# Will this change to a Trainium2 kernel pass its check?

The kernel runs 3 model parts in a row (aimv2, helium, llama1b) on the 8 cores of one Trainium2 chip. It is written with Tile and Bass and kept as a source tree under src/, which a build step joins into one file. The check builds it, runs it in the instruction-level simulator with the race detector on, and compares the outputs with a reference. The source before the change passes.

## The change

~~~diff
--- a/src/common/stream.py
+++ b/src/common/stream.py
@@ -1,5 +1,5 @@
 RING = 12
-WINDOW = 4
+WINDOW = 3
 class Stream:
     def __init__(self, tc):
         self.tc, self.nc = tc, tc.nc
--- a/src/helium/loads.py
+++ b/src/helium/loads.py
@@ -6,12 +6,12 @@
     w, first = ((b.wqkv, 0), (b.wtwin, 1024))[half]
     for c, n, name in ((0, HEADS * P, "helium_w_q"), (HEADS * P, P, "helium_w_k"), (HEADS * P + P, P, "helium_w_v")):
         src = ins[name][first : first + 1024, :].rearrange("(k p) c -> p k c", p=P)
-        loads += pieces(w, w[:, :, c : c + n], src, 1024 // n)
+        loads.append((w, w[:, :, c : c + n], src))
     if half:
         for raw, name in ((b.cosn, "helium_cos"), (b.sinn, "helium_sin")):
             loads.append((raw, raw[:], ins[name][:, :].rearrange("(t p) c -> p t c", p=P)))
     k.stream.load("load_helium", loads, after=after)
 def load_back(k, b, after):
     src = k.ins["helium_w_o"][:, :].rearrange("(k p) c -> p k c", p=P)
-    k.stream.load("load_helium_o", pieces(b.wo, b.wo[:], src, 4), after=after)
+    k.stream.load("load_helium_o", pieces(b.wo, b.wo[:], src, 8), after=after)
 
--- a/src/llama1b/loads.py
+++ b/src/llama1b/loads.py
@@ -4,17 +4,17 @@
 def load_cache(k, c, which, after):
     tensor, name = {"k": (c.kc, "llama1b_k_past"), "v": (c.vc, "llama1b_v_past")}[which]
     src = k.ins[name][:, 0, :, :].rearrange("b (p t) e -> p b t e", p=P)
-    k.stream.load("load_cache", pieces(tensor, tensor[:], src, 4), after=after)
+    k.stream.load("load_cache", pieces(tensor, tensor[:], src, 8), after=after)
 def load_front(k, c, after):
     ins, loads = k.ins, []
     for first, n, name in ((0, HEADS * HEAD, "q"), (HEADS * HEAD, HEAD, "k"), ((HEADS + 1) * HEAD, HEAD, "v")):
         src = ins[f"llama1b_w_{name}"][:, :].rearrange("(k p) c -> p k c", p=P)
         for w, tiles in ((c.wqkv[0], slice(0, FIRST)), (c.wqkv[1], slice(FIRST, KT))):
-            loads += pieces(w, w[:, :, first : first + n], src[:, tiles, :], 1280 // n)
+            loads.append((w, w[:, :, first : first + n], src[:, tiles, :]))
     for raw, name in ((c.cosn, "cos"), (c.sinn, "sin")):
         loads.append((raw, raw[:], ins[f"llama1b_{name}"][0:1, :].to_broadcast([SEQS, 32])))
     k.stream.load("load_llama1b", loads, after=after)
 def load_back(k, c, after):
     src = k.ins["llama1b_w_o"][:, :].rearrange("(k p) c -> p k c", p=P)
-    k.stream.load("load_llama1b_o", pieces(c.wo, c.wo[:], src, 4), after=after)
+    k.stream.load("load_llama1b_o", pieces(c.wo, c.wo[:], src, 8), after=after)
 
~~~

## Review

Nothing has been read yet; the change sets WINDOW from 4 to 3 and alters how the helium and llama1b loads are split. What do RING and WINDOW govern in src/common/stream.py, and which semaphores and waits does Stream.load use?

~~~text
$ cat -n src/common/stream.py | sed -n '1,80p'
1	RING = 12
2	WINDOW = 4
3	class Stream:
4	    def __init__(self, tc):
5	        self.tc, self.nc = tc, tc.nc
6	        self.ring = [tc.alloc_semaphore(f"load{i}") for i in range(RING)]
7	        self.total = [0] * RING
8	        self.next = 0
9	    def load(self, name, loads, queue="sync", after=()):
10	        done, count, engine, window = {}, {}, getattr(self.nc, queue), WINDOW if after else 0
11	        with self.tc.tile_critical(name=name, done=done):
12	            if after:
13	                engine.keepalive_nop([engine.lower_ap(t[:]) for t in after])
14	                done[self.ring[self.next % RING], 16] = [t[:] for t in after]
15	            listed = {(self.next + j) % RING for j in range(len(loads))}
16	            for tensor, dst, src in loads:
17	                i, behind = self.next % RING, (self.next - window) % RING
18	                if window:
19	                    engine.wait_ge(self.ring[behind], count.get(behind, 0 if behind in listed else self.total[behind]))
20	                self.next += 1
21	                count[i] = count.get(i, 0) + 16
22	                self.total[i] += 16
23	                engine.dma_start(dst, src).then_inc(self.ring[i], 16)
24	                done.setdefault((self.ring[i], count[i]), []).append(tensor[:])
25	def pieces(tensor, dst, src, step):
26	    n = dst.shape[1]
27	    return [(tensor, dst[:, i : min(i + step, n)], src[:, i : min(i + step, n)]) for i in range(0, n, step)]
~~~

RING is 12 semaphores; WINDOW sets, in a call with a non-empty after, how far behind a queued load waits, through count, listed or total at line 19, and done uses counts relative to the block. The hazards in view are the wait value at line 19 against increments, and semaphore reuse. The Stream code uses tile_critical with done and keepalive_nop. Which pages in docs describe their rules for semaphore counts and clears?

~~~text
$ grep -rnE 'tile_critical|keepalive_nop|done=' docs
(library or docs, not printed)
~~~

In docs the grep pointed to programming-models/02-tile.md lines 118 to 170. What are the rules for done, for value bases and for DMAs that a section does not wait for?

~~~text
$ cat -n docs/trainium-docs/programming-models/02-tile.md | sed -n '116,172p'
(library or docs, not printed)
~~~

An overview of the source tree is still missing. Which files lie in src, so that the order of layers can be followed?

~~~text
$ wc -l src/*
    1 src/NAME
   51 src/aimv2/attention.py
   11 src/aimv2/config.py
   26 src/aimv2/fold.py
   27 src/aimv2/loads.py
   22 src/aimv2/mlp_down.py
   84 src/aimv2/mlp_up.py
   42 src/aimv2/norm.py
   65 src/aimv2/plan.py
   18 src/aimv2/project.py
   39 src/aimv2/qkv.py
  206 src/build.py
   39 src/common/arena.py
   53 src/common/consts.py
   28 src/common/core.py
   41 src/common/exchange.py
   24 src/common/gains.py
   45 src/common/lanes.py
   15 src/common/matmul.py
   14 src/common/norms.py
   24 src/common/places.py
   21 src/common/play.py
    9 src/common/softmax.py
   27 src/common/stream.py
   11 src/common/types.py
    7 src/common/warm.py
   51 src/helium/attention.py
   12 src/helium/config.py
   16 src/helium/loads.py
   43 src/helium/norm.py
   44 src/helium/plan.py
   20 src/helium/project.py
   54 src/helium/qkv.py
   17 src/helium/weights.py
   22 src/llama1b/cache.py
   12 src/llama1b/config.py
   37 src/llama1b/enter.py
   19 src/llama1b/loads.py
   50 src/llama1b/mix.py
   21 src/llama1b/outputs.py
   51 src/llama1b/plan.py
   14 src/llama1b/project.py
   41 src/llama1b/qkv.py
   57 src/llama1b/scores.py
   14 src/main.py
  121 src/schedule.py
 1666 total
~~~

The docs page showed that counts of a listed semaphore start at the section entry and that Tile adds the entry count to body waits. Hazard A: line 19 on an unlisted semaphore uses the absolute total. Hazard B: section order. In which order does schedule.py issue the loads?

~~~text
$ cat -n src/schedule.py | sed -n '1,80p'
1	from contextlib import ExitStack
2	from src.aimv2 import attention as a_att
3	from src.aimv2 import fold as a_fold
4	from src.aimv2 import loads as a_loads
5	from src.aimv2 import mlp_down as a_down
6	from src.aimv2 import mlp_up as a_up
7	from src.aimv2 import norm as a_norm
8	from src.aimv2 import plan as a_plan
9	from src.aimv2 import project as a_project
10	from src.aimv2 import qkv as a_qkv
11	from src.common import arena, consts, exchange, gains
12	from src.common.core import Core
13	from src.common.play import CUT, play
14	from src.common.warm import warm
15	from src.helium import attention as h_att
16	from src.helium import loads as h_loads
17	from src.helium import norm as h_norm
18	from src.helium import plan as h_plan
19	from src.helium import project as h_project
20	from src.helium import qkv as h_qkv
21	from src.helium import weights as h_weights
22	from src.llama1b import cache as l_cache
23	from src.llama1b import enter as l_enter
24	from src.llama1b import loads as l_loads
25	from src.llama1b import mix as l_mix
26	from src.llama1b import outputs as l_outputs
27	from src.llama1b import plan as l_plan
28	from src.llama1b import project as l_project
29	from src.llama1b import qkv as l_qkv
30	from src.llama1b import scores as l_scores
31	def run(tc, ins, outs):
32	    with ExitStack() as stack:
33	        k = Core(tc, ins, outs, stack)
34	        k.pid = k.nc.gpsimd.partition_id()
35	        a = a_plan.Plan(k.arena)
36	        b = h_plan.Plan(k.arena, a.receive_end)
37	        c = l_plan.Plan(k.arena, b.work_end, b.receive_end)
38	        k.gains = gains.Gains(k.arena, k.consts.end, arena.CONSTS_END)
39	        k.own_slot = (k.nc.vector.partition_id() % 4) * 2
40	        with exchange.opened(tc, a.received + b.received + c.received, 32) as k.exchange, tc.manual_schedule():
41	            play(k, "enter", enter(k, a, b, c))
42	            play(k, "aimv2", aimv2(k, a, b, c))
43	            play(k, "helium", helium(k, a, b, c))
44	def enter(k, a, b, c):
45	    act, dve = k.act, k.dve
46	    return [
47	        (a_loads.load_entry, a),
48	        (consts.first,),
49	        CUT,
50	        (warm, 7, 5), (gains.turn, 7, 1),
51	        CUT,
52	        (a_norm.squares, a, 0, act), (a_norm.squares, a, 1, dve), (a_norm.squares, a, 2, act), (a_norm.squares, a, 3, act),
53	        (a_norm.roots, a, 0, (0,)), (a_norm.scale, a, 0), (a_norm.roots, a, 2, (2, 3)),
54	        (warm, 7, 10), (a_norm.turn, a, 0), (a_norm.copy, a, 0, dve), (warm, 7, 1), (a_norm.turn, a, 1), (a_norm.copy, a, 1, act),
55	        (a_norm.scale, a, 2), (a_qkv.gains, a, dve, range(2)),
56	        (warm, 7, 3), (a_norm.turn, a, 2), (a_norm.copy, a, 2, act), (a_norm.turn, a, 3), (a_norm.copy, a, 3, dve), (warm, 7, 2),
57	        (a_loads.load_rest, a),
58	        (h_loads.load_front, b, 0, []),
59	        (a_qkv.gains, a, act, (2, 3)), (a_qkv.gains, a, dve, range(4, 8)),
60	        (a_qkv.products, a),
61	        (a_qkv.copies, a),
62	        CUT,
63	        (consts.rest,),
64	        CUT,
65	    ]
66	def aimv2(k, a, b, c):
67	    t1, t2, t3, t0 = 1, 2, 3, 0
68	    s, e, w, m, m_send = a_att.scores, a_att.exponents, a_att.weights, a_att.mix, a_att.send
69	    on_dve, on_act = (lambda t: (a_att.copy, a, t, k.dve)), (lambda t: (a_att.copy, a, t, k.act))
70	    o, o_send = a_project.run, a_project.send
71	    gain = lambda lane, w, tiles: (a_up.gains, a, lane, w, tiles)
72	    u, sums, roots, act, turn, down, sq = a_up.products, a_up.sums, a_up.roots, a_up.activate, a_up.turn, a_down.run, a_up.squares
73	    return [
74	        (s, a, t1), (s, a, t2), (s, a, t3), (s, a, t0), (e, a, t1), (e, a, t2), (warm, 4, 2), (w, a, t1), (e, a, t3), (warm, 5, 2),
75	        on_dve(t1), (m, a, t1), (m_send, a, t1), (w, a, t2), (warm, 6, 1), on_act(t2), (e, a, t0), (m, a, t2), (m_send, a, t2),
76	        (w, a, t3), (warm, 5, 2), on_dve(t3), (m, a, t3), (m_send, a, t3), (w, a, t0), (warm, 6, 1), on_act(t0),
77	        (warm, 4, 5), (o, a, t1), (o_send, a, t1), gain(k.dve, a.wg, range(3)), (m, a, t0), (m_send, a, t0), (o, a, t2), (o_send, a, t2),
78	        gain(k.dve, a.wg, range(3, 8)), gain(k.act, a.wu, range(2)), (o, a, t3), (o_send, a, t3),
79	        gain(k.dve, a.wu, range(4, 8)), gain(k.act, a.wu, range(2, 4)),
80	        CUT, (gains.turn, 7, 2), CUT, (warm, 4, 3),
~~~

The rest of the schedule is needed for the same order. Which load calls stand in lines 81 to 121?

~~~text
$ cat -n src/schedule.py | sed -n '81,121p'
81	        (sq, a, t1, k.dve), (h_loads.load_front, b, 1, [a.sq[1]]), (h_loads.load_back, b, [a.sq[1]]),
82	        (u, a, t1, 0), (sums, a, t1), (roots, a, t1), (u, a, t1, 1), (act, a, t1), (o, a, t0), (o_send, a, t0),
83	        (sq, a, t2, k.dve), (u, a, t2, 0), (sums, a, t2), (roots, a, t2), (turn, a, t1), (warm, 2, 1),
84	        (down, a, t1), (a_down.send, a, t1), (u, a, t2, 1), (act, a, t2), (sq, a, t3, k.act), (h_weights.add_up, b, (0, 1)),
85	        (u, a, t3, 0), (sums, a, t3), (roots, a, t3), (turn, a, t2), (down, a, t2), (a_down.send, a, t2),
86	        (a_fold.run, a, t1), (a_fold.send, a, t1), (h_weights.add_up, b, range(2, 8)),
87	        (u, a, t3, 1), (sq, a, t0, k.act), (h_weights.angles, b), (act, a, t3), (u, a, t0, 0), (sums, a, t0), (roots, a, t0), (u, a, t0, 1),
88	    ]
89	def helium(k, a, b, c):
90	    u, act, turn, down, sq, sums, roots = a_up.products, a_up.activate, a_up.turn, a_down.run, a_up.squares, a_up.sums, a_up.roots
91	    t0, t3 = 0, 3
92	    def rotate(t):
93	        return [(h_norm.tables, b, t), (h_qkv.swap, b, t), (h_qkv.values, b, t), (h_qkv.rotate, b, t), (h_project.own_columns, a, b, t)]
94	    def mix(t):
95	        return [(h_att.mix, b, t, 0), (h_att.mix, b, t, 1), (h_att.send, b, t)]
96	    def front(t):
97	        return [(h_norm.squares, a, b, t), (h_qkv.products, a, b, t, 0), (h_norm.sums, b, t), (h_norm.roots, b, t),
98	                (h_qkv.products, a, b, t, 1), (h_qkv.rounded, b, t)]
99	    scores, weights = h_att.scores, h_att.weights
100	    keys = l_cache.steps(k, c)
101	    return [
102	        *front(0)[:1], (l_loads.load_cache, c, "k", [b.sq[0]]), (l_loads.load_front, c, [b.sq[0]]), (l_loads.load_cache, c, "v", [b.sq[0]]),
103	        *front(0)[1:], (a_fold.run, a, 2), (a_fold.send, a, 2), (act, a, t0), *rotate(0), (turn, a, t3), (warm, 2, 1),
104	        (scores, b, 0, 0), (scores, b, 0, 1), (warm, 2, 2), (weights, b, 0, 0), (warm, 2, 1), (weights, b, 0, 1), (turn, a, t0), (warm, 2, 2), *mix(0),
105	        (down, a, t3), (a_down.send, a, t3), *front(1), (warm, 2, 2),
106	        (h_project.run, b, 0), (l_enter.pick, b, c), (l_enter.send, c), (down, a, t0), (a_down.send, a, t0),
107	        (a_fold.run, a, t3), (a_fold.send, a, t3), *rotate(1), keys[0], (scores, b, 1, 0), (scores, b, 1, 1), keys[1],
108	        (a_fold.rows, a, 1), (a_fold.rows, a, 2), (warm, 2, 2),
109	        (l_enter.gain, c), (l_loads.load_back, c, [c.xg]), (l_qkv.products, c, 0), (l_enter.sums, c), (l_enter.roots, c), (l_qkv.products, c, 1),
110	        (l_outputs.send_rows, a, 1, 2), (l_outputs.send_y1, b, 0),
111	        (weights, b, 1, 0), (weights, b, 1, 1), (l_qkv.tables, c), (l_qkv.rotate, c), *mix(1), *keys[2:], (a_fold.rows, a, 3),
112	        (l_outputs.store_y0, a, 1, 2), (l_outputs.store_y1, b, 0),
113	        (l_scores.spread, c), *front(2)[:4], (l_scores.scores, c), *front(2)[4:], (a_fold.run, a, t0), (a_fold.rows, a, t0),
114	        (l_scores.weights, c), (l_outputs.send_rows, a, 3, 0), (warm, 4, 3),
115	        (h_norm.tables, b, 2), (h_qkv.swap, b, 2), (h_qkv.values, b, 2), (l_mix.turn, c), (h_qkv.rotate, b, 2), (h_project.own_columns, a, b, 2),
116	        (warm, 4, 2), (l_mix.values, c), (l_mix.lift, c), (l_mix.send, c), (l_outputs.store_y0, a, 3, 0),
117	        (scores, b, 2, 0), (scores, b, 2, 1), (h_project.run, b, 1),
118	        (weights, b, 2, 0), (weights, b, 2, 1), (warm, 2, 1), *mix(2), (l_outputs.send_y1, b, 1), (warm, 2, 4),
119	        (l_project.run, b, c), (l_project.send, c), (warm, 2, 8), (h_project.run, b, 2), (l_outputs.send_last, b),
120	        (l_outputs.store_y1, b, 1), (l_outputs.store_y2, c), (l_outputs.store_last, b),
121	    ]
~~~

The schedule puts the loads in the order entry, rest, helium front 0, front 1, back, cache k, llama1b front, cache v, llama1b back. The aimv2 sections start the ring, so their number of loads sets its position. How many loads does each section in src/aimv2/loads.py hold, and which have an after argument?

~~~text
$ cat -n src/aimv2/loads.py | sed -n '1,27p'
1	from src.aimv2.config import TILES
2	from src.common import gains
3	from src.common.types import P, ds
4	def load_entry(k, p):
5	    ins, x = k.ins, k.ins["aimv2_x"]
6	    rows = [(p.x[t], p.x[t][:], x[t * P : (t + 1) * P, :]) for t in range(TILES)]
7	    first = gains.loads(k, k.gains.first, gains.FIRST)
8	    projections = []
9	    for part, w in enumerate((p.w1a, p.w1b)):
10	        for i, name in enumerate(("aimv2_w_q", "aimv2_w_k", "aimv2_w_v")):
11	            src = ins[name][part * 512 : part * 512 + 512, :].rearrange("(k p) c -> p k c", p=P)
12	            projections.append((w, w[:, :, i, :], src))
13	    k.stream.load("load_gains", first, queue="scalar")
14	    k.stream.load("load_entry", rows + projections)
15	def load_rest(k, p):
16	    ins = k.ins
17	    own = ins["aimv2_x"][:, ds(k.pid * P, P)].rearrange("(t p) c -> p t c", p=P)
18	    k.nc.gpsimd.dma_start(p.xs[:], own)
19	    down = ins["aimv2_w_down"]
20	    k.stream.load("load_mlp", [
21	        (p.wo, p.wo[:], ins["aimv2_w_o"][:, :].rearrange("(k p) c -> p k c", p=P)),
22	        (p.wg, p.wg[:], ins["aimv2_w_gate"][:, :].rearrange("(k p) c -> p k c", p=P)),
23	        (p.wu, p.wu[:], ins["aimv2_w_up"][:, :].rearrange("(k p) c -> p k c", p=P)),
24	        (p.wd, p.wd[:, 0:2, :], down[0 : 2 * P, :].rearrange("(k p) c -> p k c", p=P)),
25	        (p.wd, p.wd[0:96, 2, :], down[2 * P :, :]),
26	        *gains.loads(k, k.gains.second, gains.SECOND),
27	    ])
~~~

The list lengths depend on tile shapes. What shapes and places do the llama1b tiles have?

~~~text
$ cat -n src/llama1b/plan.py | sed -n '1,51p'
1	from src.common import arena
2	from src.common.places import Places
3	from src.common.types import BF16, CORES, F32, P
4	from src.llama1b.config import COLUMNS, FIRST, HEAD, HEADS, KT, OUT, PAIRS, PAST, ROWS, SEQS, TILES
5	CACHE = {
6	    "kc": ([P, SEQS, TILES, HEAD], BF16),
7	    "vc": ([P, SEQS, TILES, HEAD], BF16),
8	    "keysT": ([P, PAIRS, PAST], BF16),
9	}
10	FRONT_A = {"wqkv0": ([P, FIRST, COLUMNS], BF16)}
11	FRONT_B = {"wqkv1": ([P, KT - FIRST, COLUMNS], BF16)}
12	BACK = {"wo": ([P, KT, OUT], BF16)}
13	EARLY = {"cosn": ([SEQS, 32], BF16), "sinn": ([SEQS, 32], BF16), "xs": ([P, 2, SEQS], BF16)}
14	WORK = {
15	    "cosf": ([SEQS, 2, 32], F32),
16	    "sinf": ([SEQS, 2, 32], F32),
17	    "sq": ([P, KT, SEQS], BF16),
18	    "xg": ([P, KT, SEQS], BF16),
19	    "raw": ([SEQS, COLUMNS], F32),
20	    "turnA": ([SEQS, HEADS + 1, HEAD], F32),
21	    "turnB": ([SEQS, HEADS + 1, HEAD], F32),
22	    "turned": ([SEQS, HEADS + 1, HEAD], BF16),
23	    "spread": ([P, PAIRS * (ROWS + 8)], BF16),
24	    "knew": ([P, SEQS], BF16),
25	    "vnew": ([SEQS, HEAD], BF16),
26	    "weights": ([ROWS, PAST + SEQS], BF16),
27	    "weightsT": ([P, TILES, ROWS], BF16),
28	    "ownT": ([SEQS, ROWS], BF16),
29	    "mixT": ([HEAD, ROWS], BF16),
30	    "mixs": ([P, 2, SEQS], BF16),
31	    "ys": ([SEQS, OUT], BF16),
32	    "mean": ([SEQS, 1], F32),
33	    "r": ([SEQS, 1], F32),
34	    "nmax": ([ROWS, 3], F32),
35	    "rsum": ([ROWS, 3], F32),
36	    "rinv": ([ROWS, 1], F32),
37	}
38	RECEIVE = {"xR": ([P, CORES, 2, SEQS], BF16), "mixR": ([P, CORES, 2, SEQS], BF16), "yN": ([SEQS, CORES, OUT], BF16)}
39	class Plan(Places):
40	    def __init__(self, arena_, work_at, receive_at):
41	        super().__init__(arena_, "l_")
42	        self.at = {}
43	        self.lay(CACHE, arena.ENTRY, arena.ENTRY_END)
44	        self.lay(FRONT_A, arena.TWIN2, arena.TWIN2_END)
45	        self.lay(FRONT_B, arena.WEIGHTS1, arena.WEIGHTS1 + 6 * arena.K)
46	        self.lay(BACK, arena.RECEIVE, arena.RECEIVE + 8 * arena.K)
47	        self.lay(EARLY, work_at, arena.WORK2_END)
48	        self.lay(WORK, arena.WORK3, arena.WORK3_END)
49	        self.receive_end = self.receive(RECEIVE, receive_at, arena.RECEIVE_END)
50	    def w_tile(self, i):
51	        return self.wqkv[0][:, i, :] if i < FIRST else self.wqkv[1][:, i - FIRST, :]
~~~

The helium tiles are the other half of the changed lists. What shapes and places do they have?

~~~text
$ cat -n src/helium/plan.py | sed -n '1,44p'
1	from src.common import arena
2	from src.common.places import Places, per
3	from src.common.types import BF16, CORES, F32, P
4	from src.helium.config import COLUMNS, HEADS, KT, OUT, OUT_KT, TILES
5	WEIGHTS = {
6	    "wqkv": ([P, KT, COLUMNS], BF16),
7	    "wtwin": ([P, KT, COLUMNS], BF16),
8	    "wo": ([P, OUT_KT, OUT], BF16),
9	}
10	WORK = {
11	    "cosn": ([P, TILES, 64], BF16),
12	    "sinn": ([P, TILES, 64], BF16),
13	    "cosf": ([P, TILES, 64, 2], F32),
14	    "sinf": ([P, TILES, 64, 2], F32),
15	    "qkT": ([P, HEADS + 1, TILES * P], BF16),
16	    "v": ([P, TILES, P], BF16),
17	    **per(TILES, "zown", [P, 2, P], BF16),
18	    **per(TILES, "table", [P, 2, P], F32),
19	    **per(TILES, "diag", [P, P], F32),
20	    **per(2, "qkb", [P, 3 * P], BF16),
21	    **per(TILES, "mixs", [P, HEADS, P], BF16),
22	    **per(TILES, "ys", [P, OUT], BF16),
23	    **per(TILES, "mean", [P, 1], F32),
24	    **per(TILES, "r", [P, 1], F32),
25	    **per(TILES * HEADS, "nmax", [P, 1], F32),
26	    **per(TILES * HEADS, "rsum", [P, 1], F32),
27	    **per(TILES * HEADS, "rinv", [P, 1], F32),
28	}
29	SOFTMAX = {**per(3, "P", [P, TILES * P], BF16), **per(3, "PT", [P, TILES, P], BF16)}
30	SQUARES = per(2, "sq", [P, KT, P], BF16)
31	ROTARY = {"turnA": ([P, 3, P], F32), "turnB": ([P, 3, P], F32)}
32	RECEIVE = {
33	    **per(TILES, "mixR", [P, CORES, HEADS, P], BF16),
34	    **per(TILES, "yN", [P, CORES, OUT], BF16),
35	}
36	class Plan(Places):
37	    def __init__(self, arena_, receive_at):
38	        super().__init__(arena_, "h_")
39	        self.at = {}
40	        self.lay(WEIGHTS, arena.WEIGHTS2, arena.WEIGHTS2_END)
41	        self.work_end = self.lay(WORK, arena.WORK2, arena.WORK2_END)
42	        self.lay(ROTARY, self.lay(SOFTMAX, arena.SOFTMAX1, arena.HEADS1), arena.HEADS1)
43	        self.lay(SQUARES, arena.HEADS1, arena.HIDDEN1)
44	        self.receive_end = self.receive(RECEIVE, receive_at, arena.RECEIVE_END)
~~~

The gains loads take ring places too. How many loads do gains.FIRST and gains.SECOND make?

~~~text
$ cat -n src/common/gains.py | sed -n '1,24p'
1	from src.common.arena import wide
2	from src.common.types import BF16, P
3	FIRST = (("aimv2_g_a", 8), ("aimv2_g_m", 8))
4	SECOND = (("helium_g_a", 16), ("llama1b_g_a", 16))
5	class Gains:
6	    def __init__(self, arena_, at, end):
7	        self.first, at = arena_.place("gain_rows1", [16, P], BF16, at, end)
8	        self.second, self.end = arena_.place("gain_rows2", [32, P], BF16, at, end)
9	def loads(k, raw, inputs):
10	    out, row = [], 0
11	    for name, n in inputs:
12	        out.append((raw, raw[row : row + n, :], k.ins[name][:].rearrange("(k p) -> k p", p=P)))
13	        row += n
14	    return out
15	def turn(k, number, which):
16	    nc, bank, columns = k.nc, k.bank[number], getattr(k.consts, f"gains{which}")
17	    raw = (k.gains.first, k.gains.second)[which - 1]
18	    rows = raw.shape[0]
19	    k.take(k.pe, number)
20	    n = k.pe.add(nc.tensor.transpose(wide(bank)[:, 0:rows], raw[:], k.consts.ident[0:rows, 0:rows]))
21	    k.pe.over(raw)
22	    k.dve.wait(n)
23	    k.give(k.dve.add(nc.vector.tensor_copy(columns[:], wide(bank)[:, 0:rows])), number, f"gains{which}")
24	    k.dve.over(bank)
~~~

The constants behind the shapes are missing. What values do the config files give to HEADS, HEAD, FIRST, KT and SEQS?

~~~text
$ grep -rnE = src/llama1b/config.py
1:SEQS, WIDTH, HEAD, HEADS, PAST = 16, 2048, 64, 4, 512
2:KT = 16
3:FIRST = 10
4:TILES = PAST // 128
5:PAIRS = SEQS // 2
6:COLUMNS = (HEADS + 2) * HEAD
7:ROWS = SEQS * HEADS
8:OUT = 256
9:EPS = 1e-06
10:SCALE = 0.125
11:GAIN = 16
12:STAT = 2
~~~

The helium constants are missing as well. What values does its config give to HEADS and the widths?

~~~text
$ grep -rnE = src/helium/config.py
1:TOKENS, HEAD, HEADS = 384, 128, 2
2:TILES = TOKENS // 128
3:KT = 8
4:OUT = 256
5:OUT_KT = 16
6:COLUMNS = 512
7:EPS = 1e-06
8:SCALE = 0.088388348
9:GAIN = 0
10:STAT = 1
~~~

Counts with all shapes read: entry uses places 0 to 11, load_mlp 12 to 18, helium front 0 19 to 21, front 1 22 to 26, back 27 and 28; no list exceeds 12. Does the changed kernel pass?

## Verdict

1. The change makes fewer, larger loads and, in the sections with a non-empty after, lets each wait for the third load before it. Slices and destinations still cover the same bytes (stream.py 25 to 27).
2. Places on the ring: entry 0 to 11, load_mlp 12 to 18, helium front 19 to 21 and 22 to 26, helium wo 27 and 28, cache k 29 and 30, llama1b front 31 to 38, cache v 39 and 40, llama1b wo 41 and 42.
3. Semaphore hazard: no list exceeds 12, so no semaphore repeats inside a section. Across sections Tile holds an increment of a listed semaphore until the count of the section before is complete (02-tile.md 157).
4. Wait hazard at stream.py 19: windowed lists hold at most 8 loads, so a semaphore behind is either unlisted, with the absolute total, or already counted in the section. Load 27 waits for load 24 on semaphore 0 at 48, the sum of loads 0, 12 and 24. Each awaited load was issued before its wait, so no deadlock.
5. Memory: each load lists its whole tensor under its own semaphore and count (stream.py 24); tensors that alloc_sbuf_tensor_at put on common bytes under different names count as aliases, and Tile orders accesses to them in ordinary code and at a section's boundary, though not within one body (02-tile.md 154). llama1b wo lies at RECEIVE and still follows the keepalive on c.xg. Remote writers were not traced further; this stays open with a small weight.
6. The heaviest risk is step 4, and it comes out clean.

Forecast: passes.

## The check

~~~text
tile_stack_aimv2_helium_llama1b.py: 44 modules, 1505 lines
Relative error of output 0 in the simulator: 4.038e-03
Relative error of output 1 in the simulator: 6.257e-03
Relative error of output 2 in the simulator: 7.531e-03
1 passed
~~~

## What the pass rests on

The changed kernel passed, with three outputs in tolerance. Its safety likely rests most on stream.py line 19, where a wait on a listed semaphore uses the count inside the section, since Tile adds the entry count. Does the kernel stop when this wait takes the running total instead?

Line 19 of src/common/stream.py gives a listed semaphore its count inside the section, because Tile adds the count at entry, and an unlisted one its absolute total. With the total in both cases, helium front 1, loads 22 to 26, waits before load 25 for load 22 on semaphore 10. The total there is 32, from loads 10 and 22, and Tile adds the entry count 16, from load 10. The wait for 48 stands on the sync engine ahead of load 34, the next one on that semaphore, so it should never be met.

~~~diff
--- a/src/common/stream.py
+++ b/src/common/stream.py
@@ -16,7 +16,7 @@
             for tensor, dst, src in loads:
                 i, behind = self.next % RING, (self.next - window) % RING
                 if window:
-                    engine.wait_ge(self.ring[behind], count.get(behind, 0 if behind in listed else self.total[behind]))
+                    engine.wait_ge(self.ring[behind], self.total[behind])
                 self.next += 1
                 count[i] = count.get(i, 0) + 16
                 self.total[i] += 16
~~~

Deadlock: the sync engine waits for ever on load10 at 48, in the second helium load section, before load 25; the run, or likely the build if it counts this, stops there.

~~~text
tile_stack_aimv2_helium_llama1b.py: 44 modules, 1505 lines
E   concourse.bass_interp.DeadlockException: Deadlock detected!
Core 1 deadlocked waiting for Sem115 (load10), sem=32 is_ge 48 in I-880
Core 1 deadlocked waiting for Sem106 (load1), sem=32 is_ge 48 in I-4675
Core 1 deadlocked waiting for Sem101 (pe), sem=79 is_ge 81 in I-4703
Core 1 deadlocked waiting for Sem104 (pool), sem=20 is_ge 25 in I-1219
Core 1 deadlocked waiting for Sem103 (dve), sem=77 is_ge 79 in I-1308
(cores stuck: [0, 1, 2, 3, 4, 5, 6, 7]; every core's waits and its program are in check.log)
1 failed
~~~

## Why

In src/common/stream.py, line 19 waits on a semaphore of the section's own list for its count within the section, and on any other for its running total. For a semaphore listed in done, Tile adds the count at the section's entry to the body's own wait_ge (02-tile.md). With the changed lists, load 25 waits for load 22 of its section on load10 at 16. The try put the running total, 32, there, and the run deadlocked with core 1 at load10, sem=32 is_ge 48: 32 plus the entry count 16 from load 10. The try altered the count base alone; it does not isolate WINDOW = 3, the larger pieces or the memory overlays, which passed together. In these runs, a windowed wait for a load of its own section held with the section's count, and the kernel stopped when that wait took the running total.

Read before the verdict: src/common/stream.py:1-80, docs/trainium-docs/programming-models/02-tile.md:116-172, src/schedule.py:1-80, src/schedule.py:81-121, src/aimv2/loads.py:1-27, src/llama1b/plan.py:1-51, src/helium/plan.py:1-44, src/common/gains.py:1-24.
